# Will this change to a Trainium2 kernel pass its check?

The kernel runs 3 model parts in a row (f5, fnetb, gmlpl) on the 8 cores of one Trainium2 chip. It is written with Tile and Bass and kept as a source tree under src/, which a build step joins into one file. The check builds it, runs it in the instruction-level simulator with the race detector on, and compares the outputs with a reference. The source before the change passes.

## The change

~~~diff
--- a/src/common/ffn.py
+++ b/src/common/ffn.py
@@ -1,7 +1,7 @@
 from src.common import packed
 from src.common.env import ACT, BF
 from src.common.section import Section
-from src.common.warm import fill
+from src.common.warm import BANK, fill
 def pick(xT, groups, blocks):
     n = 128 // groups
     return lambda k: xT[:, k % blocks, n * (k // blocks):n * (k // blocks) + n]
@@ -41,13 +41,13 @@
         at, size = self.chunks[c]
         lo, cut, hi = at // 128, (at + size // 2) // 128, (at + size) // 128
         return [self.turn(s, self.hid, blocks, self.hidT, [token]) for blocks, token in zip((range(lo, cut), range(cut, hi)), (tokens[0], tokens[-1]))]
-    def ups(self, s, x, n_k, wup, bup, busy):
+    def ups(self, s, x, n_k, wup, bup, busy, spare):
         blocks = self.W // 128
         cut = (blocks + 1) // 2
         for c, (at, size) in enumerate(self.chunks):
             packed.bias_first(self.nc, self.up_ps[c], self.G, size, self.H, bup, at)
         ins = [self.turn(s, x, b, self.xT, []) for b in (range(0, cut), range(cut, blocks)) if len(b)]
-        fill(self.env, busy, self.down_ps)
+        fill(self.env, busy, spare)
         gelu, outs = None, []
         for c in range(len(self.chunks)):
             before, gelu = gelu, self.up(s, c, n_k, wup, bup, ins)
@@ -55,9 +55,10 @@
                 outs += self.turn_hidden(s, c - 1, before)
         s.ready(s.last("pe"), wup)
         return gelu, outs
-    def downs(self, s, gelu, outs, wdown, bdown, n_k, extra=None):
+    def downs(self, s, gelu, outs, wdown, bdown, n_k, extra=None, busy=0, spare=None):
         turned = outs + self.turn_hidden(s, len(self.chunks) - 1, gelu)
         packed.bias_first(self.nc, self.down_ps, self.G, self.W, self.W, bdown)
+        fill(self.env, busy, spare)
         s.need("pe", *turned)
         mm = packed.rows_by_weight(self.nc, self.down_ps, self.G, self.W, self.W, pick(self.hidT, self.G, self.H // 128), wdown, n_k, extra=extra, opens=False)
         s.mark("pe", mm)
@@ -65,18 +66,19 @@
         self.open_banks()
         tiles = [self.xT, self.hid, self.hidT, *self.t_ps, *self.up_ps, self.down_ps, x, bup, wdown, bdown, "ident", "zeros"]
         with Section(self.env, self.tag, tiles) as s:
-            gelu, outs = self.ups(s, x, n_up, wup, bup, busy)
+            gelu, outs = self.ups(s, x, n_up, wup, bup, busy, self.down_ps)
             self.downs(s, gelu, outs, wdown, bdown, n_down, extra)
-    def run_in_two(self, x, wup, bup, n_up, wdown, bdown, n_down):
+    def run_in_two(self, x, wup, bup, n_up, wdown, bdown, n_down, busy=0):
         assert len(self.chunks) == 1
         self.open_banks(down=False)
-        with Section(self.env, self.tag + "_up", [self.xT, self.hid, *self.t_ps, *self.up_ps, x, bup, "ident"]) as s:
-            self.ups(s, x, n_up, wup, bup, 0)
+        spare = self.env.ps("warm", BANK)
+        with Section(self.env, self.tag + "_up", [self.xT, self.hid, *self.t_ps, *self.up_ps, spare, x, bup, "ident", "zeros"]) as s:
+            self.ups(s, x, n_up, wup, bup, busy, spare)
         yield
         self.open_banks(up=False)
-        self.takers = ("act", "act")
-        with Section(self.env, self.tag + "_down", [self.hid, self.hidT, *self.t_ps, self.down_ps, wdown, bdown, "ident"]) as s:
-            self.downs(s, [None], [], wdown, bdown, n_down)
+        self.takers, spare = ("act", "act"), self.env.ps("warm", BANK)
+        with Section(self.env, self.tag + "_down", [self.hid, self.hidT, *self.t_ps, self.down_ps, spare, wdown, bdown, "ident", "zeros"]) as s:
+            self.downs(s, [None], [], wdown, bdown, n_down, busy=busy, spare=spare)
 def plan(tag, width, hidden, first, last):
     return [(f"{tag}_xT", 2 * width, first, last), (f"{tag}_hid", 2 * hidden, first, last), (f"{tag}_hidT", 2 * hidden, first, last)]
 
--- a/src/f5/block.py
+++ b/src/f5/block.py
@@ -43,7 +43,7 @@
     if group is C.LATE:
         core.run(h, *weights, busy=busy)
     else:
-        yield from core.run_in_two(h, *weights)
+        yield from core.run_in_two(h, *weights, busy)
     ps = core.down_ps
     yield
     nc.vector.tensor_tensor(tmp[:], ps[:, 0:W], mod["gate_f"][:], ALU.mult)
--- a/src/f5/layer.py
+++ b/src/f5/layer.py
@@ -90,8 +90,8 @@
     def spread(group, which, name, bank):
         mod[group.name][name] = modulation.spread(env, rest, group, which, name, bank)
     late = block.run(env, C.LATE, [got[1], got[2]], mod["late"], w, dict(got=(0, 1), out=2, norm=None, ffn=(4, 5, 6, 3, 3, 7)), 3, 1,
-                     lambda: (spread(C.LATE, 5, "gate_f", 7), warm(env, 4, 2)))
-    early = block.run(env, C.EARLY, [got[0]], mod["early"], w, dict(got=(3,), out=1, norm=0, ffn=(5, 6, 2, 2, 2, 3)), 0, 0, lambda: warm(env, 6))
+                     lambda: (spread(C.LATE, 5, "gate_f", 7), warm(env, 6, 2)))
+    early = block.run(env, C.EARLY, [got[0]], mod["early"], w, dict(got=(3,), out=1, norm=0, ffn=(5, 6, 2, 2, 2, 3)), 0, 3, lambda: warm(env, 6))
     next(late)
     spread(C.LATE, 2, "gate_a", 3)
     next(late)
--- a/src/fnetb/layer.py
+++ b/src/fnetb/layer.py
@@ -6,8 +6,9 @@
     C.COS_D.some("fnetb_cos_d", (0,)), C.SIN_D.some("fnetb_sin_d", (0,)), ("f5_out", "ct_rows", tables.load_token_rows),
     C.COS_D.some("fnetb_cos_d", (1,)), C.SIN_D.some("fnetb_sin_d", (1,)),
     *C.WUP[0].entries("fnetb_w_m0up"), *C.WDOWN[0].entries("fnetb_w_m0down"),
-    *C.WUP[1].entries("fnetb_w_m1up"), *C.WDOWN[1].entries("fnetb_w_m1down"),
+    *C.WUP[1].entries("fnetb_w_m1up"),
 ]
+LAST_LOADS = C.WDOWN[1].entries("fnetb_w_m1down")
 def resume(env, landed, stage):
     env.stream.hold(landed)
     env.enter(stage)
@@ -16,7 +17,7 @@
     x1 = mixing.run(env, 0, every, tiles, own, begun)
     env.enter("fn0_ffn")
     env.x_next = env.sb("x_next", [64, C.D])
-    one, two = ffn.run(env, ex, 0, 1, x1, (0, 3, 2, 1, 4), keep_warm=7, before=2), ffn.run(env, ex, 0, 0, x1, (5, 6, 0, 1, 5), keep_warm=1, before=2)
+    one, two = ffn.run(env, ex, 0, 1, x1, (0, 3, 2, 1, 4), keep_warm=7, before=2), ffn.run(env, ex, 0, 0, x1, (5, 6, 0, 1, 5), keep_warm=3, before=2)
     next(one)
     next(two)
     meanwhile[0]()
@@ -27,7 +28,7 @@
     meanwhile[1]()
     return (lambda s: got[s // 2][:, s % 2, :], list(got.values()), env.x_next), lambda: [run_to_end(stage) for stage in (one, two)]
 def last(env, ex, g, x1, banks):
-    return ffn.run(env, ex, 1, g, x1, banks, aside=g == 0, keep_warm=5 * g, before=2 * g, wait=2 * g)
+    return ffn.run(env, ex, 1, g, x1, banks, aside=g == 0, keep_warm=g, before=2 * g, wait=g)
 def end(stage):
     run_to_end(stage)
 def store_set(env, ex, g):
--- a/src/schedule.py
+++ b/src/schedule.py
@@ -20,22 +20,22 @@
         rows = [("f5_mod", name, lambda env, n=name: env.stream.row(n, env.ins[biases[n]])) for name in biases]
         rows += [("f5_qkv", f"row_{name}", lambda env, n=name: env.stream.row(n, env.ins[norms[n]])) for name in norms]
         late = [("f5_front", "late consts", lambda env: env.consts.late(env))]
-        env.loads = f5.HEAD + f5.loads(rows, gmlpl.EARLY_LOADS) + late + fnetb.LOADS + gmlpl.LOADS
+        env.loads = f5.HEAD + f5.loads(rows, gmlpl.EARLY_LOADS) + late + fnetb.LOADS + gmlpl.LOADS + fnetb.LAST_LOADS
         with tc.manual_schedule():
             with round_of(env, {**f5_config.BUFFERS, **fnetb_config.FIRST_BUFFERS}) as ex:
                 env.consts = consts.Consts(env, lambda: env.enter("start"))
                 env.enter("x0")
                 every, late, early = f5.run(env, ex)
-                fillers = (lambda: (next(early), fnetb_tables.affine(env, 0, "b", (2, 3)),
-                                    fnetb_tables.affine(env, 1, "a", (2, 3)), warm(env, 2)), lambda: env.enter("f5_early"))
+                fillers = (lambda: (next(early), fnetb_tables.affine(env, 0, "b", (4, 0)), warm(env, 3),
+                                    fnetb_tables.affine(env, 1, "a", (2, 3)), warm(env, 3)), lambda: env.enter("f5_early"))
                 slot = lambda s: every[s // 2][:, s % 2, :]
+                warm(env, 4, 3)
                 begun = mixing.begin(env, 0, slot, every[1])
-                warm(env, 2, 3)
                 x, complete = fnetb.first(env, ex, slot, [every[1], every[0]], late, begun, fillers)
                 early = run_to_end(early)
                 begun, landed = mixing.begin(env, 1, x[0], x[1][0]), ex.landed["x1_all0"]
                 complete()
-                warm(env, 3)
+                warm(env, 1)
             with round_of(env, {**f5_config.REST_BUFFERS, **fnetb_config.LAST_BUFFERS, **gmlpl_config.BUFFERS}) as ex:
                 fnetb.resume(env, landed, "fn1_mix")
                 tail(env, ex, mixing.run(env, 1, *x, begun), every, late, early)
@@ -53,13 +53,14 @@
     folded.scale("side", w["gm_side"][0])
     folded.join("side", w["gm_side"][0])
     folded.side_bias(*w["gm_side"], 3)
+    warm(env, 3)
     next(hot)
     next(cold)
     fnetb.resume(env, ex.landed["m1_got1q1"], "gm_in")
     f5.store_late(env, every)
     folded.scale("gate", w["gm_gate"][0], by_act=True)
-    folded.gate_bias(*w["gm_gate"], 4)
     y1 = next(hot)
+    folded.gate_bias(*w["gm_gate"], 6)
     gm = gmlpl.run(env, ex, y1, cold)
     next(gm)
     next(cold)
~~~

## Review

The diff adds PSUM tiles named warm, a BANK import from src.common.warm, and many changed warm and fill counts. Which lines of src/ define warm, fill and BANK, and which bank does each call name?

~~~text
$ grep -rnE 'warm\(|fill\(|BANK|"warm"|keep_warm|busy|def ps\b|def ps\(' src
src/gmlpl/enter.py:15:    warm(env, 2)
src/gmlpl/spatial.py:47:    warm(env, 4)
src/schedule.py:30:                                    fnetb_tables.affine(env, 1, "a", (2, 3)), warm(env, 2)), lambda: env.enter("f5_early"))
src/schedule.py:33:                warm(env, 2, 3)
src/schedule.py:38:                warm(env, 3)
src/schedule.py:50:    warm(env, 4)
src/schedule.py:67:    warm(env, 3, 4)
src/schedule.py:81:    warm(env, 14)
src/common/warm.py:1:BANK = 7
src/common/warm.py:2:def warm(env, n, bank=BANK):
src/common/warm.py:4:        fill(env, n, env.ps("warm", bank))
src/common/warm.py:5:def fill(env, n, ps):
src/common/arena.py:4:BANK = 2048
src/common/arena.py:54:        return self.psum.tile(list(shape), dtype, name=name, offset=first * BANK)
src/common/env.py:22:    def ps(self, name, bank, shape=(128, 512), dtype=F32):
src/common/ffn.py:44:    def ups(self, s, x, n_k, wup, bup, busy):
src/common/ffn.py:50:        fill(self.env, busy, self.down_ps)
src/common/ffn.py:64:    def run(self, x, wup, bup, n_up, wdown, bdown, n_down, extra=None, busy=0):
src/common/ffn.py:68:            gelu, outs = self.ups(s, x, n_up, wup, bup, busy)
src/common/norms.py:4:    def __init__(self, env, tag, groups, width, eps, bank=None, keep_warm=0, before=0):
src/common/norms.py:6:        self.before, self.behind = before, keep_warm
src/common/norms.py:19:            warm(self.env, self.before + self.behind)
src/common/norms.py:25:        warm(self.env, self.before)
src/common/norms.py:28:        warm(self.env, self.behind)
src/fnetb/mixing.py:40:    norm = norms.Norm(env, f"ln_a{sub}", 2, C.W, C.EPS, keep_warm=6)
src/fnetb/layer.py:19:    one, two = ffn.run(env, ex, 0, 1, x1, (0, 3, 2, 1, 4), keep_warm=7, before=2), ffn.run(env, ex, 0, 0, x1, (5, 6, 0, 1, 5), keep_warm=1, before=2)
src/fnetb/layer.py:30:    return ffn.run(env, ex, 1, g, x1, banks, aside=g == 0, keep_warm=5 * g, before=2 * g, wait=2 * g)
src/fnetb/ffn.py:5:def run(env, ex, sub, g, x1, banks, aside=False, keep_warm=0, before=0, wait=0):
src/fnetb/ffn.py:14:    warm(env, wait)
src/fnetb/ffn.py:22:    norm = norms.Norm(env, f"ln_b{sub}{g}", 4, W, C.EPS, None if aside else banks[1], keep_warm, before)
src/f5/layer.py:23:    qkv.fill(env, heads)
src/f5/layer.py:36:    warm(env, 2, 6)
src/f5/layer.py:38:    warm(env, 3, 6)
src/f5/layer.py:40:    warm(env, 2, 6)
src/f5/layer.py:43:    warm(env, 2, 6)
src/f5/layer.py:45:    warm(env, 3, 6)
src/f5/layer.py:47:    warm(env, 2, 6)
src/f5/layer.py:52:    warm(env, 4, 6)
src/f5/layer.py:93:                     lambda: (spread(C.LATE, 5, "gate_f", 7), warm(env, 4, 2)))
src/f5/layer.py:94:    early = block.run(env, C.EARLY, [got[0]], mod["early"], w, dict(got=(3,), out=1, norm=0, ffn=(5, 6, 2, 2, 2, 3)), 0, 0, lambda: warm(env, 6))
(46 lines in all)
~~~

The list (40 of 46 lines shown) put BANK = 7 at src/common/warm.py:1, and fill at line 5 takes a PSUM tile. The hunks pass a warm tile of bank 7 into ups and downs, with spare defaulting to None in downs. Which banks does Ffn open, what do its Sections cover, and which engine reads them?

~~~text
$ cat -n src/common/ffn.py | sed -n '1,80p'
1	from src.common import packed
2	from src.common.env import ACT, BF
3	from src.common.section import Section
4	from src.common.warm import fill
5	def pick(xT, groups, blocks):
6	    n = 128 // groups
7	    return lambda k: xT[:, k % blocks, n * (k // blocks):n * (k // blocks) + n]
8	class Ffn:
9	    def __init__(self, env, tag, groups, width, hidden, banks):
10	        self.env, self.nc, self.tag, self.G, self.W, self.H = env, env.nc, tag, groups, width, hidden
11	        self.chunks = [(at, min(512, hidden - at)) for at in range(0, hidden, 512)]
12	        self.banks = banks
13	        self.xT = env.sb(f"{tag}_xT", [128, width // 128, 128])
14	        self.hid, self.hidT = env.sb(f"{tag}_hid", [128, hidden]), env.sb(f"{tag}_hidT", [128, hidden // 128, 128])
15	        self.turns, self.takers = 0, ("dve", "act")
16	    def open_banks(self, up=True, down=True):
17	        env, tag, banks = self.env, self.tag, self.banks
18	        self.t_ps = [env.ps(f"{tag}_t{i}", banks[i], (128, 4, 128), BF) for i in range(2)]
19	        self.up_ps = [env.ps(f"{tag}_u{i}", banks[2 + i]) for i in range(len(self.chunks))] if up else []
20	        self.down_ps = env.ps(f"{tag}_d", banks[5]) if down else None
21	        self.free = [None, None]
22	    def turn(self, s, src, blocks, out, tokens):
23	        i = self.turns % 2
24	        self.turns += 1
25	        ps, engine = self.t_ps[i], self.takers[i]
26	        s.need("pe", self.free[i], *tokens)
27	        for j in blocks:
28	            mm = self.nc.tensor.transpose(ps[:, j - blocks.start, :], src[:, 128 * j:128 * j + 128], self.env.consts.ident[:])
29	        s.need(engine, s.mark("pe", mm))
30	        copy = self.nc.scalar.copy if engine == "act" else self.nc.vector.tensor_copy
31	        self.free[i] = s.mark(engine, copy(out[:, blocks.start:blocks.stop, :], ps[:, 0:len(blocks), :]))
32	        return self.free[i]
33	    def up(self, s, c, n_k, wup, bup, tokens):
34	        at, size = self.chunks[c]
35	        s.need("pe", *tokens)
36	        mm = packed.rows_by_weight(self.nc, self.up_ps[c], self.G, size, self.H, pick(self.xT, self.G, self.W // 128), wup, n_k, at=at, opens=False)
37	        s.need("act", s.mark("pe", mm))
38	        cuts = (0, size // 2, size) if c == len(self.chunks) - 1 else (0, size)
39	        return [s.mark("act", self.nc.scalar.activation(self.hid[:, at + a:at + b], self.up_ps[c][:, a:b], ACT.Gelu_apprx_tanh)) for a, b in zip(cuts, cuts[1:])]
40	    def turn_hidden(self, s, c, tokens):
41	        at, size = self.chunks[c]
42	        lo, cut, hi = at // 128, (at + size // 2) // 128, (at + size) // 128
43	        return [self.turn(s, self.hid, blocks, self.hidT, [token]) for blocks, token in zip((range(lo, cut), range(cut, hi)), (tokens[0], tokens[-1]))]
44	    def ups(self, s, x, n_k, wup, bup, busy):
45	        blocks = self.W // 128
46	        cut = (blocks + 1) // 2
47	        for c, (at, size) in enumerate(self.chunks):
48	            packed.bias_first(self.nc, self.up_ps[c], self.G, size, self.H, bup, at)
49	        ins = [self.turn(s, x, b, self.xT, []) for b in (range(0, cut), range(cut, blocks)) if len(b)]
50	        fill(self.env, busy, self.down_ps)
51	        gelu, outs = None, []
52	        for c in range(len(self.chunks)):
53	            before, gelu = gelu, self.up(s, c, n_k, wup, bup, ins)
54	            if c >= 1:
55	                outs += self.turn_hidden(s, c - 1, before)
56	        s.ready(s.last("pe"), wup)
57	        return gelu, outs
58	    def downs(self, s, gelu, outs, wdown, bdown, n_k, extra=None):
59	        turned = outs + self.turn_hidden(s, len(self.chunks) - 1, gelu)
60	        packed.bias_first(self.nc, self.down_ps, self.G, self.W, self.W, bdown)
61	        s.need("pe", *turned)
62	        mm = packed.rows_by_weight(self.nc, self.down_ps, self.G, self.W, self.W, pick(self.hidT, self.G, self.H // 128), wdown, n_k, extra=extra, opens=False)
63	        s.mark("pe", mm)
64	    def run(self, x, wup, bup, n_up, wdown, bdown, n_down, extra=None, busy=0):
65	        self.open_banks()
66	        tiles = [self.xT, self.hid, self.hidT, *self.t_ps, *self.up_ps, self.down_ps, x, bup, wdown, bdown, "ident", "zeros"]
67	        with Section(self.env, self.tag, tiles) as s:
68	            gelu, outs = self.ups(s, x, n_up, wup, bup, busy)
69	            self.downs(s, gelu, outs, wdown, bdown, n_down, extra)
70	    def run_in_two(self, x, wup, bup, n_up, wdown, bdown, n_down):
71	        assert len(self.chunks) == 1
72	        self.open_banks(down=False)
73	        with Section(self.env, self.tag + "_up", [self.xT, self.hid, *self.t_ps, *self.up_ps, x, bup, "ident"]) as s:
74	            self.ups(s, x, n_up, wup, bup, 0)
75	        yield
76	        self.open_banks(up=False)
77	        self.takers = ("act", "act")
78	        with Section(self.env, self.tag + "_down", [self.hid, self.hidT, *self.t_ps, self.down_ps, wdown, bdown, "ident"]) as s:
79	            self.downs(s, [None], [], wdown, bdown, n_down)
80	def plan(tag, width, hidden, first, last):
~~~

The same list placed warm at src/common/warm.py:2 and fill at line 5; of their bodies it held only line 4, warm's call of fill. How does fill act when n is 0 and ps is None, which operands does it read, and does warm open a critical section that fill inside a Section lacks?

~~~text
$ cat -n src/common/warm.py | sed -n '1,20p'
1	BANK = 7
2	def warm(env, n, bank=BANK):
3	    if n:
4	        fill(env, n, env.ps("warm", bank))
5	def fill(env, n, ps):
6	    mm = None
7	    for _ in range(n):
8	        mm = env.nc.tensor.matmul(ps[:, 0:512], env.consts.zeros[:, 0:128], env.consts.zeros[:], start=True, stop=True)
9	    return mm
~~~

In src/common/warm.py fill writes columns 0:512 of ps with zeros and skips the loop for n = 0, so ps = None is harmless with busy = 0. The first schedule.py hunk moves fnetb_w_m1down behind gmlpl.LOADS. Which lines name the stream, its loads and the tiles of fnetb_w_m1down?

~~~text
$ grep -rnE 'LOADS|\.loads|class Stream|stream\.(hold|row|take|get|load|next|enter|until)|m1down|def entries|def some|def enter|class Section' src
src/gmlpl/layer.py:6:EARLY_LOADS = [("f5_mod", "gm_pos", tables.load_token_weights)]
src/gmlpl/layer.py:7:LOADS = [("fn1_mix", "gm_side", lambda env: tables.input_weights(env, C.WSIDE, "bside", C.WIDE)),
src/gmlpl/tables.py:7:    return w.load(env, env.ins["gmlpl_w_in0"][:, cols]), env.stream.row(row, env.ins["gmlpl_b_in0"][cols])
src/gmlpl/tables.py:12:    env.stream.load(w, [(w[:], env.ins["gmlpl_w_pos0"].rearrange("(p q) s -> p q s", q=2))])
src/gmlpl/tables.py:14:    env.stream.load(b, [(b[:], env.ins["gmlpl_b_pos0"].rearrange("s a -> a s"))])
src/schedule.py:20:        rows = [("f5_mod", name, lambda env, n=name: env.stream.row(n, env.ins[biases[n]])) for name in biases]
src/schedule.py:21:        rows += [("f5_qkv", f"row_{name}", lambda env, n=name: env.stream.row(n, env.ins[norms[n]])) for name in norms]
src/schedule.py:23:        env.loads = f5.HEAD + f5.loads(rows, gmlpl.EARLY_LOADS) + late + fnetb.LOADS + gmlpl.LOADS
src/common/section.py:6:class Section:
src/common/stream.py:16:class Stream:
src/common/stream.py:58:    def entries(self, key, engine=None):
src/common/stream.py:61:    def some(self, key, tiles, stage=None):
src/common/stream.py:71:                env.stream.load(tile, [(view, rows)], engine and getattr(env.nc, engine), RUN if 2 * self.width > RUN else None)
src/common/consts.py:41:        env.stream.load(self.picks, [(self.picks[:], self.table[:, :])])
src/common/consts.py:55:        env.stream.load(full, [(full[:], env.nc.inline_tensor(m.reshape(128, 64), name="fold_picks")[:, :])])
src/common/env.py:8:        self.loads, self.w = [], {}
src/common/env.py:14:    def enter(self, stage):
src/common/env.py:15:        for first, name, load in self.loads:
src/fnetb/layer.py:3:BIASES = {"bup0": "fnetb_b_m0up", "bdown0": "fnetb_b_m0down", "bup1": "fnetb_b_m1up", "bdown1": "fnetb_b_m1down"}
src/fnetb/layer.py:5:LOADS = [
src/fnetb/layer.py:9:    *C.WUP[1].entries("fnetb_w_m1up"), *C.WDOWN[1].entries("fnetb_w_m1down"),
src/fnetb/layer.py:12:    env.stream.hold(landed)
src/fnetb/tables.py:9:        env.stream.load(rows, own_rows(rows, env.ins[key], 0, 2, env.pid))
src/f5/layer.py:85:    env.stream.hold(ex.landed["got2"])
src/f5/front.py:8:        env.stream.load(x, [(x[:], env.ins["f5_x"][128 * i:128 * i + 128, :])], env.nc.scalar if i == 1 else None, SHORT if i >= 3 else None)
src/f5/rope.py:13:    env.stream.load(cs, [(cs[:, i], env.ins[name].rearrange("(p i) c -> p i c", i=6)) for i, name in enumerate(("f5_cos", "f5_sin"))])
src/f5/rope.py:15:    env.stream.load(full, [(full[:, 0:128], picks[:, 0:128]), (full[0:64, 128:384], picks[0:64, 128:384])])
src/f5/block.py:8:    env.stream.load(x, own_rows(x, env.ins["f5_x"], group.first, group.n_sets, env.pid, group.G))
src/f5/qkv.py:5:    env.stream.load(w, [(w[:].rearrange("p k n -> p (k n)"), env.ins[f"f5_w_{name}"].rearrange("(p k) n -> p (k n)", k=8))])
src/f5/qkv.py:8:    env.stream.load(b, [(b[0:1, 128 * i:128 * i + 128], env.ins[f"f5_b_{name}"].rearrange("(a n) -> a n", a=1)) for i, name in enumerate("qkv")], env.nc.scalar)
src/f5/modulation.py:6:    env.stream.load(cond, [(cond[:], env.ins["f5_cond"][:, :])], env.nc.scalar)
src/f5/modulation.py:10:    env.stream.load(b, [(b[:], env.ins["f5_b_mod"].rearrange("(m n) -> m n", m=6))], env.nc.scalar)
src/f5/modulation.py:15:        env.stream.load(w, [(w[:], env.ins["f5_w_mod"][:, 1024 * m:1024 * m + 1024])])
~~~

The list showed Stream at src/common/stream.py:16, entries at 58, some at 61, and env.enter at src/common/env.py:14. Does moving the m1down entries last change a queue order, a hold or a semaphore that an earlier load counts on?

~~~text
$ cat -n src/common/stream.py | sed -n '1,80p'
1	from concourse import mybir
2	from src.common.env import F32
3	RING = 14
4	RUN = 2048
5	SHORT = 512
6	BIAS_ROWS = {
7	    "bout": ("bias", 0, 0, 1024),
8	    "bo": ("bias", 0, 1024, 1024), "bup": ("bias", 32, 0, 2048),
9	    "bdown": ("bias", 32, 2048, 1024), "bup0": ("bias", 0, 2048, 384), "bup1": ("bias", 0, 2432, 384),
10	    "bdown0": ("bias", 64, 0, 768), "bdown1": ("bias", 64, 768, 768),
11	    "bside": ("bias_gm", 0, 0, 384), "bgate": ("bias_gm", 0, 384, 384),
12	    **{f"{kind}{sub}": ("norms", 32 * sub, 768 * i, 768) for sub in range(2) for i, kind in enumerate(("ga", "ba", "gb", "bb"))},
13	    "g_in": ("norms", 64, 0, 1024), "b_in": ("norms", 64, 1024, 1024), "g_s": ("norms", 64, 2048, 384), "b_s": ("norms", 64, 2432, 384),
14	}
15	BIAS_BYTES = {"bias": 6144, "bias_gm": 1536, "norms": 6144}
16	class Stream:
17	    def __init__(self, env):
18	        self.env = env
19	        self.sems = [env.tc.alloc_semaphore(f"stream{i}") for i in range(RING)]
20	        self.n, self.gate = 0, None
21	    def load(self, tile, pieces, engine=None, run=None):
22	        if engine is self.env.nc.gpsimd:
23	            for dst, src in pieces:
24	                engine.dma_start(dst, src)
25	            return
26	        sem, gate, self.gate = self.sems[self.n % RING], self.gate, None
27	        self.n += 1
28	        with self.env.tc.tile_critical(name=f"load{self.n}", done={(sem, 16 * len(pieces)): [tile[:]]}) as section:
29	            if gate is not None:
30	                info = mybir.DependencyInfo(mybir.DependencyClass.Sync, mybir.DependencyReason.DATA)
31	                self.env.tc.add_manual_dep(section, gate.ins.name, info, reason="the exchange has the DMA engines first")
32	            for dst, src in pieces:
33	                (engine or self.env.nc.sync).dma_start(dst, src, max_dma_last_dim=run).then_inc(sem, 16)
34	    def hold(self, ins):
35	        self.gate = ins
36	    def row(self, name, src):
37	        tile_name, line, at, width = BIAS_ROWS[name]
38	        tile = self.env.bias[tile_name]
39	        view = tile[line:line + 1, at:at + width]
40	        engine = self.env.nc.gpsimd if tile_name == "norms" else self.env.nc.sync
41	        engine.dma_start(view, src.rearrange("(a n) -> a n", a=1))
42	        return Row(tile, view, self.env.consts.ones[line:line + 1, :])
43	class Row:
44	    def __init__(self, tile, view, ones):
45	        self.tile, self.view, self._ones = tile, view, ones
46	    def __call__(self, col, width):
47	        return self.view[:, col:col + width]
48	    def ones(self, n):
49	        return self._ones[:, 0:n]
50	class Blocks:
51	    def __init__(self, name, n_k, width, step, first, last):
52	        self.name, self.n_k, self.width, self.step, self.last = name, n_k, width, step, last
53	        n = n_k // step
54	        self.first = [first] * n if isinstance(first, str) else first
55	        self.tiles = [None] * n
56	    def plan(self):
57	        return [(f"{self.name}.{i}", 2 * self.step * self.width, first, self.last) for i, first in enumerate(self.first)]
58	    def entries(self, key, engine=None):
59	        stages = list(dict.fromkeys(self.first))
60	        return [(stage, self.name, lambda env, stage=stage: self.load(env, env.ins[key], stage, engine)) for stage in stages]
61	    def some(self, key, tiles, stage=None):
62	        return stage or self.first[tiles[0]], self.name, lambda env: self.load(env, env.ins[key], tiles=tiles)
63	    def load(self, env, src, stage=None, engine=None, tiles=None):
64	        for i, first in enumerate(self.first):
65	            if i in tiles if tiles else stage in (None, first):
66	                lo, tile = 128 * self.step * i, env.sb(f"{self.name}.{i}", [128, self.step, self.width])
67	                rows = src[lo:lo + 128 * self.step, :].rearrange("(k p) n -> p k n", p=128)
68	                view = tile[:]
69	                if self.step == 1:
70	                    view, rows = tile[:, 0, :], rows[:, 0, :]
71	                env.stream.load(tile, [(view, rows)], engine and getattr(env.nc, engine), RUN if 2 * self.width > RUN else None)
72	                self.tiles[i] = tile
73	        return self
74	    def __call__(self, k, col, width):
75	        return self.tiles[k // self.step][:, k % self.step, col:col + width]
76	def spread_row(env, name, row, groups, bank):
77	    width = row.view.shape[1] // groups
78	    t, ps, n = env.sb(name, [128, width]), env.ps(f"{name}_ps", bank), 128 // groups
79	    for g in range(groups):
80	        env.nc.tensor.matmul(ps[n * g:n * g + n, 0:width], row.ones(n), row(width * g, width), start=True, stop=True)
~~~

The same list showed Section at src/common/section.py:6; both new Sections add spare and zeros as tiles. How do need and mark attach waits, and does ready free a weight tile early?

~~~text
$ cat -n src/common/section.py | sed -n '1,70p'
1	from src.common.stream import Blocks, Row
2	SETS = 3
3	def claim(env, act, dve):
4	    env.nc.scalar.copy(act, env.consts.zeros[0:1, 0:1])
5	    env.nc.vector.memset(dve, 0.0)
6	class Section:
7	    def __init__(self, env, name, tiles):
8	        self.env, self.nc, self.name, self.tiles = env, env.nc, name, []
9	        for tile in tiles:
10	            self.touch(tile)
11	        if not hasattr(env, "section_sems"):
12	            env.section_sems = [{e: env.tc.alloc_semaphore(f"sec{i}_{e}") for e in ("pe", "act", "dve")} for i in range(SETS)]
13	            env.sections = 0
14	        self.sems = env.section_sems[env.sections % SETS]
15	        env.sections += 1
16	        self.engines = {"pe": env.nc.tensor, "act": env.nc.scalar, "dve": env.nc.vector}
17	        self.marked = dict.fromkeys(self.sems, 0)
18	        self.seen = {e: dict.fromkeys(self.sems, 0) for e in self.sems}
19	        self.done = {}
20	    def __enter__(self):
21	        self.guard = self.env.tc.tile_critical(name=self.name, done=self.done)
22	        self.guard.__enter__()
23	        return self
24	    def __exit__(self, *error):
25	        for engine, n in self.marked.items():
26	            if n and not error[0]:
27	                self.done.setdefault((self.sems[engine], n), []).extend(t[:] for t in self.tiles)
28	        return self.guard.__exit__(*error)
29	    def touch(self, used):
30	        if isinstance(used, str):
31	            used = [getattr(self.env.consts, used)]
32	        elif isinstance(used, Row):
33	            used = [used.tile, self.env.consts.ones]
34	        elif isinstance(used, Blocks):
35	            used = used.tiles
36	        else:
37	            used = [used]
38	        self.tiles += [tile for tile in used if all(tile is not t for t in self.tiles)]
39	    def mark(self, engine, instruction):
40	        instruction.then_inc(self.sems[engine], 1)
41	        self.marked[engine] += 1
42	        return engine, self.marked[engine]
43	    def need(self, engine, *tokens):
44	        latest = {}
45	        for token in tokens:
46	            if token is not None:
47	                latest[token[0]] = max(latest.get(token[0], 0), token[1])
48	        for source, value in latest.items():
49	            if self.seen[engine][source] < value:
50	                self.engines[engine].wait_ge(self.sems[source], value)
51	                self.seen[engine][source] = value
52	    def last(self, engine):
53	        return engine, self.marked[engine]
54	    def ready(self, token, *tiles):
55	        tiles = [t for tile in tiles for t in (tile.tiles if isinstance(tile, Blocks) else [tile])]
56	        self.done.setdefault((self.sems[token[0]], token[1]), []).extend(t[:] for t in tiles)
~~~

The run_in_two hunk lets block.run in src/f5/block.py pass busy, and src/f5/layer.py changes its arguments 0, 0 to 0, 3. Which argument is busy?

~~~text
$ cat -n src/f5/block.py | sed -n '1,60p'
1	from src.common import ffn, norms, packed
2	from src.common.cores import own_rows
3	from src.common.env import ALU, BF
4	from src.common.warm import warm
5	from src.f5 import config as C
6	def load_rows(env, group):
7	    x = env.sb(f"x_{group.name}", [128, group.W])
8	    env.stream.load(x, own_rows(x, env.ins["f5_x"], group.first, group.n_sets, env.pid, group.G))
9	    return x
10	def turn_mix(env, group, g, got, mixT, bank):
11	    nc, ps = env.nc, env.ps(f"got_ps{g}_{group.name}", bank, (128, 2, 128), BF)
12	    for q in range(2):
13	        landed = nc.tensor.transpose(ps[:, q, :], got[:, q, :], env.consts.ident[:])
14	    out = mixT[:, :, 32 * g:32 * g + 32].rearrange("e r (p q) -> e q r p", q=2)
15	    (nc.scalar.copy if g or group is C.EARLY else nc.vector.tensor_copy)(out, ps[:].rearrange("e q (r p) -> e q r p", r=8))
16	    return landed
17	def run(env, group, got, mod, w, banks, before, busy, meanwhile):
18	    nc, n, W, name = env.nc, group.rows, group.W, group.name
19	    mixT = env.sb(f"mixT_{name}", [128, 8, n])
20	    for g, mine in enumerate(got):
21	        turn_mix(env, group, g, mine, mixT, banks["got"][g])
22	    ps = env.ps(f"o_ps_{name}", banks["out"])
23	    packed.bias_first(nc, ps, group.G, W, W, w["bo"])
24	    tmp, x1 = env.fp(f"tmp_{name}", [128, W]), env.fp(f"x1_{name}", [128, W])
25	    for tile in (tmp, x1):
26	        nc.vector.memset(tile[0:1, 0:1], 0.0)
27	    norm = norms.Norm(env, f"ln_{name}", group.G, W, C.EPS, banks["norm"])
28	    yield
29	    packed.rows_by_weight(nc, ps, group.G, W, W, lambda k: mixT[:, k, :], w["wo"], 8, opens=False)
30	    yield
31	    nc.vector.tensor_tensor(tmp[:], ps[:, 0:W], mod["gate_a"][:], ALU.mult)
32	    nc.vector.tensor_tensor(x1[:], tmp[:], w[f"own_{name}"][:], ALU.add)
33	    yield
34	    warm(env, before)
35	    norm.measure(x1[:])
36	    meanwhile()
37	    norm.root()
38	    h = env.sb(f"h_{name}", [128, W])
39	    norm.apply(x1[:], mod["scale"][:], mod["shift"][:], tmp[:], h[:])
40	    yield
41	    core = ffn.Ffn(env, name, group.G, W, 2 * W, banks["ffn"])
42	    weights = (w["wup"], w["bup"], 8, w["wdown"], w["bdown"], 16)
43	    if group is C.LATE:
44	        core.run(h, *weights, busy=busy)
45	    else:
46	        yield from core.run_in_two(h, *weights)
47	    ps = core.down_ps
48	    yield
49	    nc.vector.tensor_tensor(tmp[:], ps[:, 0:W], mod["gate_f"][:], ALU.mult)
50	    y = env.sb(f"y_{name}", [128, 1024])
51	    nc.vector.tensor_tensor(y[:, 0:W], tmp[:], x1[:], ALU.add)
52	    for lo, hi in ((W, 768), (768, 1024)):
53	        while lo < hi:
54	            g, c = divmod(lo, W)
55	            size = min(W - c, hi - lo)
56	            nc.vector.tensor_copy(y[0:n, lo:lo + size], y[n * g:n * g + n, c:c + size])
57	            lo += size
58	        if hi == 768:
59	            yield y
60	    return y
~~~

The last hunks of src/fnetb/layer.py change keep_warm and wait, which src/fnetb/ffn.py:5 takes, and line 14 calls warm with wait. Which yields, PSUM banks and Norm calls do these counts touch, and does group 0 with keep_warm 0 differ?

~~~text
$ cat -n src/fnetb/ffn.py | sed -n '1,60p'
1	from src.common import norms, packed, split
2	from src.common.warm import warm
3	from src.fnetb import config as C
4	W = C.D // 4
5	def run(env, ex, sub, g, x1, banks, aside=False, keep_warm=0, before=0, wait=0):
6	    nc, w = env.nc, env.w
7	    tag = f"fn{sub}{g}"
8	    every = ex.gather_rows(f"m{sub}_all{g}", x1[32 * g:32 * g + 32, :])
9	    yield
10	    block = split.block_in_steps if aside else split.block
11	    parts = yield from block(env, tag, every, w[f"wup{sub}"], w[f"bup_c{sub}"], w[f"wdown{sub}"], C.D, banks[0:4])
12	    got = ex.scatter_parts(f"m{sub}_got{g}", parts)
13	    yield
14	    warm(env, wait)
15	    ps = env.ps(f"{tag}_down", banks[4])
16	    own = lambda c: packed.row_picks(env.consts.ident, x1, range(32 * g, 32 * g + 32), W * c, W)
17	    if aside:
18	        yield ps, [*got, w[f"bdown{sub}"], x1, "fold", "ident"]
19	    mm = split.fold(env, ps, got, C.D, w[f"bdown{sub}"], own)
20	    if aside:
21	        yield mm
22	    norm = norms.Norm(env, f"ln_b{sub}{g}", 4, W, C.EPS, None if aside else banks[1], keep_warm, before)
23	    norm.measure(ps[:, 0:W])
24	    norm.root()
25	    rows = env.sb(f"{tag}_rows", [128, C.D])
26	    norm.apply(ps[:, 0:W], w[f"gb{sub}"][:], w[f"bb{sub}"][:], env.fp(f"{tag}_tmp", [128, W])[:], rows[:, 0:W])
27	    if sub == 0:
28	        norms.spread(nc, rows, 4)
29	        yield ex.gather_rows(f"x1_all{g}", rows[0:32, :])
30	        nc.scalar.copy(env.x_next[32 * g:32 * g + 32, :], rows[0:32, :])
31	    else:
32	        yield rows
33	        norms.spread(nc, rows, 4, (1, 2), (1, 2))
34	        yield
35	        norms.spread(nc, rows, 4, (3,), (3,))
36	        ex.gather_rows(f"y1_all{g}", rows[0:32, :])
37	def store(env, ex, g):
38	    (env.nc.sync if g else env.nc.scalar).dma_start(env.outs[1][256 * g:256 * g + 256, :].rearrange("(p q) c -> p q c", q=2), ex[f"y1_all{g}"][:])
~~~

In src/f5/block.py busy reaches both early Sections as 3, and src/f5/layer.py gives the late Ffn bank 7 for down_ps, the bank of the new warm tiles; late reads that PSUM at block.py:49. Which order do next(late), next(early) and the final reads follow?

~~~text
$ cat -n src/f5/layer.py | sed -n '76,130p'
76	    return Attention(env, *heads, values), rest
77	def run(env, ex):
78	    w = env.w
79	    heads = qkv.open_heads(env)
80	    attention, rest = head(env, ex, heads)
81	    env.enter("f5_att")
82	    mixed = attention.run()
83	    env.nc.scalar.activation(env.sb("table", [1, 8])[:], env.consts.zeros[0:1, 0:8], ACT.Gelu_apprx_tanh)
84	    got = {g: ex.scatter(f"got{g}", mixed[g][:]) for g in (1, 2)}
85	    env.stream.hold(ex.landed["got2"])
86	    env.enter("f5_sent")
87	    got[0] = ex.scatter("got0", mixed[0][:])
88	    gmlpl_tables.mask(env, w["gm_pos"][0])
89	    mod = {"late": {}, "early": {}}
90	    def spread(group, which, name, bank):
91	        mod[group.name][name] = modulation.spread(env, rest, group, which, name, bank)
92	    late = block.run(env, C.LATE, [got[1], got[2]], mod["late"], w, dict(got=(0, 1), out=2, norm=None, ffn=(4, 5, 6, 3, 3, 7)), 3, 1,
93	                     lambda: (spread(C.LATE, 5, "gate_f", 7), warm(env, 4, 2)))
94	    early = block.run(env, C.EARLY, [got[0]], mod["early"], w, dict(got=(3,), out=1, norm=0, ffn=(5, 6, 2, 2, 2, 3)), 0, 0, lambda: warm(env, 6))
95	    next(late)
96	    spread(C.LATE, 2, "gate_a", 3)
97	    next(late)
98	    env.enter("f5_out")
99	    spread(C.LATE, 4, "scale", 4)
100	    spread(C.LATE, 3, "shift", 5)
101	    next(late)
102	    next(late)
103	    env.enter("f5_norm")
104	    next(late)
105	    env.consts.finish(env, w["late consts"])
106	    env.enter("f5_ffn")
107	    next(early)
108	    spread(C.EARLY, 2, "gate_a", 4)
109	    next(early)
110	    for which, name, bank in ((4, "scale", 5), (3, "shift", 6), (5, "gate_f", 3)):
111	        spread(C.EARLY, which, name, bank)
112	    warm(env, 2, 2)
113	    y_late = next(late)
114	    every = {s: ex.gather_rows(f"y{1 + s}_all", y_late[32 * s:32 * s + 32, 0:768]) for s in (1, 0)}
115	    run_to_end(late)
116	    for _ in range(2):
117	        next(early)
118	    w["ct"] = fnetb_tables.token_tables(env, w["ct_rows"])
119	    for sub in range(2):
120	        fnetb_tables.columns(env, sub, 1 + sub)
121	    fnetb_tables.affine(env, 0, "a", (4, 5))
122	    w["pos"] = gmlpl_tables.token_weights(env, *w["gm_pos"])
123	    return every, y_late, early
124	def send_rest(ex, y_late, y_early):
125	    ex.gather_rows("y_early_all", y_early[0:32, :])
126	    ex.gather_rows("y_late_end", y_late[:, 768:1024], (0, 1))
127	def store_late(env, every):
128	    block.store(env, {1 + s: every[s][:] for s in (0, 1)}, 0, 768)
129	def store_rest(env, ex):
130	    block.store(env, {1 + s: ex["y_late_end"][:, 2 * s:2 * s + 2, :] for s in (0, 1)}, 768, 256)
~~~

The schedule hunks move warm calls, folded.gate_bias and the last loads. Which statements lie between the yields of early, late, hot and cold, and which banks do the moved lines name around them?

~~~text
$ cat -n src/schedule.py | sed -n '18,86p'
18	        env.stream = Stream(env)
19	        biases, norms = {**f5.BIASES, **fnetb.BIASES, **gmlpl.BIASES}, {**fnetb.NORM_ROWS, **gmlpl.NORM_ROWS}
20	        rows = [("f5_mod", name, lambda env, n=name: env.stream.row(n, env.ins[biases[n]])) for name in biases]
21	        rows += [("f5_qkv", f"row_{name}", lambda env, n=name: env.stream.row(n, env.ins[norms[n]])) for name in norms]
22	        late = [("f5_front", "late consts", lambda env: env.consts.late(env))]
23	        env.loads = f5.HEAD + f5.loads(rows, gmlpl.EARLY_LOADS) + late + fnetb.LOADS + gmlpl.LOADS
24	        with tc.manual_schedule():
25	            with round_of(env, {**f5_config.BUFFERS, **fnetb_config.FIRST_BUFFERS}) as ex:
26	                env.consts = consts.Consts(env, lambda: env.enter("start"))
27	                env.enter("x0")
28	                every, late, early = f5.run(env, ex)
29	                fillers = (lambda: (next(early), fnetb_tables.affine(env, 0, "b", (2, 3)),
30	                                    fnetb_tables.affine(env, 1, "a", (2, 3)), warm(env, 2)), lambda: env.enter("f5_early"))
31	                slot = lambda s: every[s // 2][:, s % 2, :]
32	                begun = mixing.begin(env, 0, slot, every[1])
33	                warm(env, 2, 3)
34	                x, complete = fnetb.first(env, ex, slot, [every[1], every[0]], late, begun, fillers)
35	                early = run_to_end(early)
36	                begun, landed = mixing.begin(env, 1, x[0], x[1][0]), ex.landed["x1_all0"]
37	                complete()
38	                warm(env, 3)
39	            with round_of(env, {**f5_config.REST_BUFFERS, **fnetb_config.LAST_BUFFERS, **gmlpl_config.BUFFERS}) as ex:
40	                fnetb.resume(env, landed, "fn1_mix")
41	                tail(env, ex, mixing.run(env, 1, *x, begun), every, late, early)
42	def tail(env, ex, x1, every, late, early):
43	    env.enter("fn1_ffn")
44	    folded, w = gmlpl_tables.Folded(env, 1), env.w
45	    w["folded"] = folded
46	    hot, cold = fnetb.last(env, ex, 1, x1, (0, 1, 2, 3, 4)), fnetb.last(env, ex, 0, x1, (5, 6, 0, 1, 5))
47	    next(hot)
48	    next(cold)
49	    fnetb.resume(env, ex.landed["m1_all0"], "fn1_early")
50	    warm(env, 4)
51	    fnetb_tables.affine(env, 1, "b", (3, 4))
52	    gmlpl_tables.norms(env, (5, 6))
53	    folded.scale("side", w["gm_side"][0])
54	    folded.join("side", w["gm_side"][0])
55	    folded.side_bias(*w["gm_side"], 3)
56	    next(hot)
57	    next(cold)
58	    fnetb.resume(env, ex.landed["m1_got1q1"], "gm_in")
59	    f5.store_late(env, every)
60	    folded.scale("gate", w["gm_gate"][0], by_act=True)
61	    folded.gate_bias(*w["gm_gate"], 4)
62	    y1 = next(hot)
63	    gm = gmlpl.run(env, ex, y1, cold)
64	    next(gm)
65	    next(cold)
66	    folded.join("gate", w["gm_gate"][0])
67	    warm(env, 3, 4)
68	    next(gm)
69	    f5.send_rest(ex, late, early)
70	    next(gm)
71	    next(hot)
72	    next(gm)
73	    next(cold)
74	    next(cold)
75	    f5.store_rest(env, ex)
76	    next(hot, None)
77	    next(cold, None)
78	    next(gm)
79	    for g in (1, 0):
80	        fnetb.store_set(env, ex, g)
81	    warm(env, 14)
82	    next(gm, None)
~~~

Open hazards: bank 6 of moved gate_bias (schedule.py:61) against cold's banks 5, 6, 0, 1 (line 46), and the load order. Bank 7 closed on one side: late_d is read at layer.py:113, before early's Sections. src/fnetb/ffn.py:1 imports split from src.common; what does block_in_steps keep open in bank 6 across yields?

~~~text
$ cat -n src/common/split.py | sed -n '1,75p'
1	from src.common import packed
2	from src.common.env import ACT, BF
3	from src.common.section import Section, claim
4	T = 256
5	class Split:
6	    def __init__(self, env, tag, n_blocks, banks):
7	        self.env, self.nc, self.tag, self.n_blocks, self.banks = env, env.nc, tag, n_blocks, banks
8	        self.xT = env.sb(f"{tag}_xT", [128, n_blocks, 2, 128]) if n_blocks else None
9	        if n_blocks:
10	            claim(env, self.xT[0:1, n_blocks // 2, 0, 0:1], self.xT[0:1, 0, 0, 0:1])
11	    def open_banks(self, n=4):
12	        self.ps = [self.env.ps(f"{self.tag}_ps{i}", bank) for i, bank in enumerate(self.banks[:n])]
13	        self.free, self.used = [None] * n, 0
14	    def bank(self, s):
15	        i = self.used % len(self.ps)
16	        self.used += 1
17	        s.touch(self.ps[i])
18	        s.need("pe", self.free[i])
19	        return self.ps[i], i
20	    def turn(self, s, every):
21	        tokens, at = [], 0
22	        for part, engine in enumerate(("dve", "act", "dve")):
23	            n = -(-(self.n_blocks - at) // (3 - part))
24	            ps, i = self.bank(s)
25	            view = ps[:].bitcast(BF)[:, 0:n * 256].rearrange("p (k q t) -> p k q t", k=n, q=2)
26	            for k in range(n):
27	                for q in range(2):
28	                    lo = 128 * (at + k)
29	                    mm = self.nc.tensor.transpose(view[:, k, q, :], every[:, q, lo:lo + 128], self.env.consts.ident[:])
30	            s.need(engine, s.mark("pe", mm))
31	            copy = self.nc.scalar.copy if engine == "act" else self.nc.vector.tensor_copy
32	            self.free[i] = s.mark(engine, copy(self.xT[:, at:at + n], view))
33	            tokens.append(self.free[i])
34	            at += n
35	        return tokens
36	    def inner(self, s, out, w, n_k, bias, tokens, which=range(3)):
37	        last = []
38	        for c in which:
39	            ps, i = self.bank(s)
40	            for k in range(n_k):
41	                if k % 2 == 0:
42	                    s.need("pe", tokens[min(3 * k // n_k, 2)] if tokens else None)
43	                mm = self.nc.tensor.matmul(ps[:, 0:T], w(k, 128 * c, 128), self.xT[:, k].rearrange("p q t -> p (q t)"), start=k == 0, stop=k == n_k - 1)
44	            s.need("act", s.mark("pe", mm))
45	            self.free[i] = s.mark("act", self.nc.scalar.activation(out[:, c, :], ps[:, 0:T], ACT.Gelu_apprx_tanh, bias=bias[:, c:c + 1]))
46	            last.append(self.free[i])
47	        return last
48	    def partial(self, s, parts, zT, w, width, tokens):
49	        half, tokens = width // 2, [None] * (3 - len(tokens)) + tokens
50	        for q in range(2):
51	            for n in range(2):
52	                ps, i = self.bank(s)
53	                for c in range(3):
54	                    s.need("pe", tokens[c])
55	                    mm = packed.full(self.nc, ps[:, 0:half], zT[:, c, 128 * q:128 * q + 128], w(c, half * n, half), c == 0, c == 2)
56	                engine = ("dve", "act")[n]
57	                s.need(engine, s.mark("pe", mm))
58	                copy = self.nc.scalar.copy if n else self.nc.vector.tensor_copy
59	                self.free[i] = s.mark(engine, copy(parts[q][:, half * n:half * n + half], ps[:, 0:half]))
60	                s.ready(self.free[i], parts[q])
61	def block_in_steps(env, tag, every, wup, bup, wdown, width, banks):
62	    b = Split(env, tag, 6, banks)
63	    hidT, parts = env.sb(f"{tag}_hidT", [128, 3, T]), parts_of(env, tag, width)
64	    b.open_banks()
65	    with Section(env, f"{tag}_0", [b.xT, hidT, every, wup, bup, "ident"]) as s:
66	        b.inner(s, hidT, wup, 6, bup, b.turn(s, every), range(2))
67	    yield
68	    b.open_banks()
69	    with Section(env, f"{tag}_1", [b.xT, hidT, wup, bup, wdown]) as s:
70	        b.partial(s, parts, hidT, wdown, width, b.inner(s, hidT, wup, 6, bup, [], range(2, 3)))
71	    return parts
72	def parts_of(env, tag, width):
73	    return [env.sb(f"{tag}_part{q}", [128, width]) for q in range(2)]
74	def block(env, tag, every, wup, bup, wdown, width, banks):
75	    b = Split(env, tag, 6, banks)
~~~

split.py:64-71 reopens the banks after the yield and its Sections drain the banks through marked copies and activations, so bank 6 carries nothing across cold's pause. The load order remains open: which stages and tile counts do WDOWN, WUP, WSIDE and the gm_gate entries have, and does a gate or ring slot move?

~~~text
$ grep -rnE '(WDOWN|WUP|WSIDE|WGATE) = |Blocks\(|"gm_side"|"gm_gate"|"fn1_early"|"fn1_ffn"|"gm_in"|def gate_bias|def affine|STAGES' src
src/gmlpl/config.py:8:WSIDE = Blocks("wside", 8, MINE, 8, "fn1_mix", "fn1_ffn")
src/gmlpl/config.py:9:WGATE = Blocks("wgate", 8, MINE, 8, "fn1_early", "gm_in")
src/gmlpl/config.py:10:WOUT = Blocks("wout", 3, D, 3, "gm_in", "gm_out")
src/gmlpl/config.py:15:    ("gm_gain", 32, "fn0_ffn", "gm_in"), ("gm_bias", 32, "fn0_ffn", "gm_in"), ("side_b", 1536, "fn1_ffn", "gm_in"),
src/gmlpl/config.py:16:    ("gate_b", 32, "gm_in", "gm_mix"), ("wside_m", 4608, "fn1_ffn", "gm_in"), ("wgate_m", 4608, "fn1_early", "gm_mix"), ("g_s", 768, "fn1_ffn", "gm_mix"),
src/gmlpl/config.py:17:    ("b_s", 768, "fn1_ffn", "gm_mix"), ("h_rows", 1536, "fn1_ffn", "gm_in"),
src/gmlpl/config.py:18:    ("h_all", 3072, "fn1_mix", "gm_in"), ("gm_xT", 3072, "gm_in", "gm_in"), ("side", 1536, "gm_in", "gm_mix"),
src/gmlpl/config.py:19:    ("side_st", 64, "gm_in", "gm_mix"), ("side_row", 512, "gm_in", "gm_mix"), ("side_got", 512, "fn1_mix", "gm_mix"),
src/gmlpl/config.py:20:    ("side_ev", 448, "gm_in", "gm_mix"), ("side_mv", 32, "gm_in", "gm_mix"), ("side_tmp", 1536, "gm_mix", "gm_mix"),
src/gmlpl/config.py:21:    ("side_n", 1536, "gm_mix", "gm_out"), ("gateT", 1536, "gm_in", "gm_out"), ("zT", 1536, "gm_mix", "gm_out"),
src/gmlpl/config.py:24:] + norms.plan("ln_in", 4, "fn1_ffn", "gm_in")
src/gmlpl/layer.py:7:LOADS = [("fn1_mix", "gm_side", lambda env: tables.input_weights(env, C.WSIDE, "bside", C.WIDE)),
src/gmlpl/layer.py:8:         ("fn1_early", "gm_gate", lambda env: tables.input_weights(env, C.WGATE, "bgate", 0)), ("gm_in", "gm_out", tables.output_weights)]
src/gmlpl/tables.py:61:    def gate_bias(self, w, row, bank):
src/schedule.py:11:STAGES = ["start", "x0", "x1", "f5_mod", "f5_front", "f5_qkv", "f5_att", "f5_sent", "f5_out", "f5_norm", "f5_ffn",
src/schedule.py:12:          "fn0_mix", "fn0_ffn", "fn0_rest", "f5_early", "fn1_mix", "fn1_ffn", "fn1_early", "gm_in", "gm_mix", "gm_out", "end"]
src/schedule.py:17:        env = Env(tc, ins, outs, Arena(sbuf, psum, plan, STAGES, LIMIT))
src/schedule.py:43:    env.enter("fn1_ffn")
src/schedule.py:49:    fnetb.resume(env, ex.landed["m1_all0"], "fn1_early")
src/schedule.py:53:    folded.scale("side", w["gm_side"][0])
src/schedule.py:54:    folded.join("side", w["gm_side"][0])
src/schedule.py:55:    folded.side_bias(*w["gm_side"], 3)
src/schedule.py:58:    fnetb.resume(env, ex.landed["m1_got1q1"], "gm_in")
src/schedule.py:60:    folded.scale("gate", w["gm_gate"][0], by_act=True)
src/schedule.py:61:    folded.gate_bias(*w["gm_gate"], 4)
src/schedule.py:66:    folded.join("gate", w["gm_gate"][0])
src/fnetb/config.py:11:COS_D = Blocks("cd", 6, D, 3, "f5_out", "fn1_mix")
src/fnetb/config.py:12:SIN_D = Blocks("sd", 6, D, 3, "f5_out", "fn1_mix")
src/fnetb/config.py:13:WUP = [Blocks(f"wup{s}", 6, MINE, 6, ("fn0_mix", "fn0_rest")[s], ("f5_early", "gm_mix")[s]) for s in range(2)]
src/fnetb/config.py:14:WDOWN = [Blocks(f"wdown{s}", 3, D, 3, ("fn0_mix", "fn1_mix")[s], ("f5_early", "gm_mix")[s]) for s in range(2)]
src/fnetb/config.py:28:    PLAN += [(f"{_k}_a{_s}", 768, ("f5_ffn", "fn0_ffn")[_s], _m) for _k in "gb"] + [(f"{_k}_b{_s}", 384, ("fn0_ffn", "fn1_ffn")[_s], _end) for _k in "gb"]
src/fnetb/config.py:30:        _a, _b = (("fn0_ffn", "f5_early"), ("fn1_ffn", "gm_mix" if _g == 0 else "fn1_ffn"))[_s]
src/fnetb/config.py:37:    PLAN += [(f"x1_all{_g}", 3072, "start", "fn1_mix"), (f"fn0{_g}_rows", 1536, "fn0_ffn", "f5_early"), (f"fn1{_g}_rows", 1536, "fn1_ffn", "end"), (f"y1_all{_g}", 3072, "fn1_mix", "end")]
src/fnetb/tables.py:23:def affine(env, sub, norm, banks):
src/f5/config.py:20:WO = Blocks("wo", 8, D, 4, "f5_mod", "f5_ffn")
src/f5/config.py:21:WUP = Blocks("wup", 8, HID, 1, "f5_mod", "f5_early")
src/f5/config.py:22:WDOWN = Blocks("wdown", 16, D, 4, "f5_front", "f5_early")
src/f5/config.py:43:    ("y1_all", 3072, "start", "gm_in"), ("y2_all", 3072, "start", "gm_in"), ("y_late_end", 2048, "fn1_mix", "gm_in"), ("y_early_all", 4096, "fn1_mix", "gm_in"),
src/f5/config.py:50:             (f"y_{_n}", 2048, "f5_ffn", "gm_in")]
~~~

The list answered: WDOWN[1] (fnetb/config.py:14) and WSIDE (gmlpl/config.py:8) both start at fn1_mix, each with one tile, so two loads trade places and the gate of stream.py:26 moves to gm_side. Arena placement, the library's reuse of stream semaphores and gate_bias's body stayed unread. Does the changed kernel pass the check?

## Verdict

1. The change adds zero matmuls in early's two Sections, moves warm calls and banks, moves gate_bias to bank 6 after next(hot), and loads m1down behind gm_side.
2. Bank 7: late_d also lies there (f5/layer.py:92). Its read, block.py:49, comes with next(late) at layer.py:113, before early reaches its Sections. In ffn.py the fills stand before a later PE mark, and the diff lists spare and zeros in the Sections, so section.py:24-27 covers them. Ffn.run hands ups down_ps as spare and leaves downs at its defaults, spare None with busy 0; for downs warm.py:7 then loops zero times.
3. Bank 6: cold owns banks 5, 6, 0, 1 and pauses in block_in_steps. split.py:65-68 finishes the copies in Section _0 and opens new PSUM tiles after the yield, so no value crosses. Hot uses banks 0 to 4. The body of gate_bias was not read; its order after scale and before gmlpl.run remains.
4. Banks 3, 4 and 0 of the moved warm and affine: ffn one has at most gathered (fnetb/ffn.py:8-9), and early opens bank 3 later. mixing.begin's banks were not read, so this is open but likely harmless.
5. Loads: WDOWN[1] and WSIDE are one tile each at fn1_mix. Their order and ring semaphores swap; the gate passes to gm_side on the same sync queue. How the library orders semaphore reuse was not read; this is the weightiest open risk, likely harmless because both loads keep one piece of 16.
6. No hazard was found firing.

Forecast: passes.

## The check

~~~text
tile_stack_f5_fnetb_gmlpl.py: 34 modules, 1767 lines
Relative error of output 0 in the simulator: 2.362e-03
Relative error of output 1 in the simulator: 4.553e-03
Relative error of output 2 in the simulator: 6.138e-03
1 passed
~~~

## What the pass rests on

The check passed, with relative errors up to 6.138e-03. In the changed downs the fill stands between bias_first and the accumulating matmuls, so a spare bank other than down_ps likely matters most. How do bias_first and rows_by_weight in src/common/packed.py set start and opens?

~~~text
$ grep -rnE 'def |start=|opens|matmul' src/common/packed.py
1:def rows_by_weight(nc, ps, groups, width, stride, lhs, rhs, n_k, bias=None, extra=None, at=0, ks=None, opens=True, closes=True):
17:                mm = nc.tensor.matmul(out[g * n:(g + 1) * n, lo:lo + size], left, right, start=opens and k == 0, stop=closes and k == len(terms[g]) - 1)
19:def bias_first(nc, ps, groups, width, stride, bias, at=0):
22:        nc.tensor.matmul(ps[g * n:g * n + n, 0:width], bias.ones(n), bias(g * stride + at, width), start=True, stop=False)
23:def full(nc, out, left, right, start, stop):
25:        mm = nc.tensor.matmul(out[lo:lo + 64], left[:, lo:lo + 64], right, start=start, stop=stop)
27:def two(first, second, n_k):
29:def row_picks(ident, src, rows, lo, width, n=64):
31:def picks(ident, src, n, w, rows, lo, width):
~~~

The patch would point the fill of downs at down_ps, whose bias likely comes from the Row bdown. Which lines of src/f5 name the down bias?

~~~text
$ grep -rnE 'bdown|b_down|f5_b_' src/f5
src/f5/config.py:10:    "f5_b_q": (EIGHT,), "f5_b_k": (EIGHT,), "f5_b_v": (EIGHT,),
src/f5/layer.py:8:BIASES = {"bo": "f5_b_o", "bup": "f5_b_up", "bdown": "f5_b_down"}
src/f5/block.py:42:    weights = (w["wup"], w["bup"], 8, w["wdown"], w["bdown"], 16)
src/f5/qkv.py:8:    env.stream.load(b, [(b[0:1, 128 * i:128 * i + 128], env.ins[f"f5_b_{name}"].rearrange("(a n) -> a n", a=1)) for i, name in enumerate("qkv")], env.nc.scalar)
src/f5/modulation.py:10:    env.stream.load(b, [(b[:], env.ins["f5_b_mod"].rearrange("(m n) -> m n", m=6))], env.nc.scalar)
~~~

The diff showed downs with fill behind bias_first. What are the exact lines of downs and of the two Sections of run_in_two?

~~~text
$ cat -n src/common/ffn.py | sed -n '44,82p'
44	    def ups(self, s, x, n_k, wup, bup, busy, spare):
45	        blocks = self.W // 128
46	        cut = (blocks + 1) // 2
47	        for c, (at, size) in enumerate(self.chunks):
48	            packed.bias_first(self.nc, self.up_ps[c], self.G, size, self.H, bup, at)
49	        ins = [self.turn(s, x, b, self.xT, []) for b in (range(0, cut), range(cut, blocks)) if len(b)]
50	        fill(self.env, busy, spare)
51	        gelu, outs = None, []
52	        for c in range(len(self.chunks)):
53	            before, gelu = gelu, self.up(s, c, n_k, wup, bup, ins)
54	            if c >= 1:
55	                outs += self.turn_hidden(s, c - 1, before)
56	        s.ready(s.last("pe"), wup)
57	        return gelu, outs
58	    def downs(self, s, gelu, outs, wdown, bdown, n_k, extra=None, busy=0, spare=None):
59	        turned = outs + self.turn_hidden(s, len(self.chunks) - 1, gelu)
60	        packed.bias_first(self.nc, self.down_ps, self.G, self.W, self.W, bdown)
61	        fill(self.env, busy, spare)
62	        s.need("pe", *turned)
63	        mm = packed.rows_by_weight(self.nc, self.down_ps, self.G, self.W, self.W, pick(self.hidT, self.G, self.H // 128), wdown, n_k, extra=extra, opens=False)
64	        s.mark("pe", mm)
65	    def run(self, x, wup, bup, n_up, wdown, bdown, n_down, extra=None, busy=0):
66	        self.open_banks()
67	        tiles = [self.xT, self.hid, self.hidT, *self.t_ps, *self.up_ps, self.down_ps, x, bup, wdown, bdown, "ident", "zeros"]
68	        with Section(self.env, self.tag, tiles) as s:
69	            gelu, outs = self.ups(s, x, n_up, wup, bup, busy, self.down_ps)
70	            self.downs(s, gelu, outs, wdown, bdown, n_down, extra)
71	    def run_in_two(self, x, wup, bup, n_up, wdown, bdown, n_down, busy=0):
72	        assert len(self.chunks) == 1
73	        self.open_banks(down=False)
74	        spare = self.env.ps("warm", BANK)
75	        with Section(self.env, self.tag + "_up", [self.xT, self.hid, *self.t_ps, *self.up_ps, spare, x, bup, "ident", "zeros"]) as s:
76	            self.ups(s, x, n_up, wup, bup, busy, spare)
77	        yield
78	        self.open_banks(up=False)
79	        self.takers, spare = ("act", "act"), self.env.ps("warm", BANK)
80	        with Section(self.env, self.tag + "_down", [self.hid, self.hidT, *self.t_ps, self.down_ps, spare, wdown, bdown, "ident", "zeros"]) as s:
81	            self.downs(s, [None], [], wdown, bdown, n_down, busy=busy, spare=spare)
82	def plan(tag, width, hidden, first, last):
~~~

The last lines gave downs at ffn.py:58-64: bias_first opens down_ps with start=True, rows_by_weight adds with opens=False. warm.py:8 uses start=True, so a fill there would likely erase the bias. No printed line showed whether the bias data or the reference bias is nonzero. Does pointing the fill at down_ps change the outputs?

The separate spare bank guards the bias that packed.bias_first leaves open in down_ps before the weight matmuls add to it with opens=False. The fill writes zeros with start=True over 512 columns and 128 rows. Pointed at down_ps between these two, it should overwrite the bias of the early down projection. All of these writes stand on PE in program order; the early rows should lose bdown.

~~~diff
--- a/src/common/ffn.py
+++ b/src/common/ffn.py
@@ -58,7 +58,7 @@
     def downs(self, s, gelu, outs, wdown, bdown, n_k, extra=None, busy=0, spare=None):
         turned = outs + self.turn_hidden(s, len(self.chunks) - 1, gelu)
         packed.bias_first(self.nc, self.down_ps, self.G, self.W, self.W, bdown)
-        fill(self.env, busy, spare)
+        fill(self.env, busy, self.down_ps)
         s.need("pe", *turned)
         mm = packed.rows_by_weight(self.nc, self.down_ps, self.G, self.W, self.W, pick(self.hidT, self.G, self.H // 128), wdown, n_k, extra=extra, opens=False)
         s.mark("pe", mm)
~~~

Wrong values are likely: the kernel should build and run without a race or deadlock, but the early rows should lack the down bias, so an output likely exceeds the tolerance if the bias data is nonzero.

~~~text
tile_stack_f5_fnetb_gmlpl.py: 34 modules, 1767 lines
E   concourse._compat.FailWithoutRetryException: tile_critical(done=...) section critical_2021_early_down (traced at src/common/section.py:22): no instruction of the body reads or writes warm_2020: name an access that no operand shows in a keepalive_nop (read) or clobber_nop (write) before it
1 failed
~~~

## Why

The changed kernel passes. In src/common/ffn.py each early Section lists spare, a warm tile in bank 7, and its body fills that tile; section.py:24-27 puts the listed tiles into done. The try bears this pairing out for early_down alone: with the tile listed but no longer filled, the build refused the section. The runs do not isolate the order in bank 7, the moved gate_bias or the swapped loads.

The verdict was right; the try slipped in its patch. It pointed the fill at down_ps but left spare in the list, so no instruction of the body accessed warm_2020. What such a fill does to the bias stayed untested.

In these runs early_down failed at the build when it listed a warm tile its body left untouched, and held when it listed none or filled the one listed.

Read before the verdict: src/common/ffn.py:1-80, src/common/warm.py:1-20, src/common/stream.py:1-80, src/common/section.py:1-70, src/f5/block.py:1-60, src/fnetb/ffn.py:1-60, src/f5/layer.py:76-130, src/schedule.py:18-86, src/common/split.py:1-75.
